# Will this change to a Trainium2 kernel pass its check?

The kernel runs 3 model parts in a row (siglip, confl, internlm) on the 8 cores of one Trainium2 chip. It is written with Tile and Bass and kept as a source tree under src/, which a build step joins into one file. The check builds it, runs it in the instruction-level simulator with the race detector on, and compares the outputs with a reference. The source before the change passes.

## The change

~~~diff
--- a/src/common/exchange.py
+++ b/src/common/exchange.py
@@ -5,6 +5,4 @@
     return nc.gpsimd.remote_dma_broadcast_einops(out, src, remote_sem=sem, local_sem=s.sent, rearrange="R (S i) u f -> S (R i) u f")
 def prepare(nc, s):
     nc.gpsimd.remote_sem_update_broadcast(s.hello, s.sent, release=[])
-def mark(nc, s, sem):
-    nc.gpsimd.remote_sem_update_broadcast(sem, s.sent, release=[])
 
--- a/src/common/sems.py
+++ b/src/common/sems.py
@@ -6,7 +6,7 @@
 cv_act sent norm_in2 kt_pe kt_act il_pe il_dve il_act il_sq fold_dve il_fold
 fold_pe fold_w fold_k hand_pe y_dve""".split()
 HALVES = ["own_pe", "own_dve", "own_act", "res_in"]
-REMOTE = ["gat0", "gat1", "sct00", "sct01", "sct10", "sct11", "conv", "yout0", "yout1", "yout2", "last", "free", "hello", "diag0", "diag1", "diag2", "diag3", "diag4"]
+REMOTE = ["gat0", "gat1", "sct00", "sct01", "sct10", "sct11", "conv", "yout0", "yout1", "yout2", "last", "free", "hello"]
 class Sems:
     def __init__(self, tc):
         for n in LOCAL:
--- a/src/confl/plan.py
+++ b/src/confl/plan.py
@@ -19,19 +19,17 @@
 def load(nc, a, stream, ins):
     g = lambda n: ins[f"confl_{n}"]
     put = lambda i, out, in_: stream.load(nc.sync, i, out, in_)
-    row = lambda n: put(ROW[n][0], a["brow"][:, ROW[n][1], 0:256], g(n).rearrange("(g w) -> g w", g=4))
     put(F1UP, a["cw_f1up"][:, :, :], rows(g("w_f1up"), 8))
     put(F1DOWN, a["cw_f1down"][:, :, :], rows(g("w_f1down"), 4))
     for i, n in enumerate("qkv"):
         put(WQ + i, a["cw_qkv"][:, i, :, :], rows(g(f"w_{n}"), 8))
     put(WO, a["cw_o"][:, :, :], rows(g("w_o"), 1))
+    put(PW2, a["cw_pw2"][:, :, :], rows(g("w_pw2"), 1))
+def load_rows(nc, a, stream, ins):
+    for n, (i, k) in ROW.items():
+        stream.load(nc.scalar, i, a["brow"][:, k, 0:256], ins[f"confl_{n}"].rearrange("(g w) -> g w", g=4))
     for i, n in enumerate(("cos", "sin")):
-        put(COS + i, a["cs"][:, i, :, :], g(n).rearrange("(p t) e -> p t e", t=4))
-    row("b_f1down")
-    row("b_o")
-    put(PW2, a["cw_pw2"][:, :, :], rows(g("w_pw2"), 1))
-    row("b_pw2")
-    row("b_f2down")
+        stream.load(nc.scalar, COS + i, a["cs"][:, i, :, :], ins[f"confl_{n}"].rearrange("(p t) e -> p t e", t=4))
 def load_gated(nc, a, s, ins, pid):
     for i in range(2):
         src = rows(ins["confl_w_pw1"], 8)[:, :, bass.ds(pid * 128 + 1024 * i, 128)]
@@ -39,7 +37,7 @@
 def norm_rows(nc, s, ins, rows):
     for i, n in enumerate(NORM):
         for j in range(2):
-            nc.sync.dma_start(out=rows[2 * i + j, :], in_=ins["confl_" + ("g_", "b_")[j] + n]).then_inc(s.row_in, 16)
+            nc.scalar.dma_start(out=rows[2 * i + j, :], in_=ins["confl_" + ("g_", "b_")[j] + n]).then_inc(s.row_in, 16)
 def norms(nc, a, s, rows):
     nc.sync.wait_ge(s.row_in, 160)
     for g in range(4):
--- a/src/prologue.py
+++ b/src/prologue.py
@@ -26,11 +26,14 @@
     nc.vector.tensor_copy(a["biasA"][:, :], ps[:, 0:9])
     nc.vector.tensor_copy(a["gainA"][:, :], ps[:, 9:18]).then_inc(s.col_dve, 1)
     return pid
+def small(nc, a, s, stream, ins, rows):
+    splan.load_rows(nc, a, stream, ins)
+    cplan.load_rows(nc, a, stream, ins)
+    cplan.norm_rows(nc, s, ins, rows)
+    splan.load_norm(nc, a, s, ins)
 def weights(nc, a, s, stream, ins, rows):
-    cplan.norm_rows(nc, s, ins, rows)
     nc.sync.wait_ge(s.gat[1], ARRIVE)
     splan.load_rest(nc, a, s, stream, ins)
-    splan.load_rows(nc, a, s, stream, ins)
     cplan.load(nc, a, stream, ins)
     cplan.norms(nc, a, s, rows)
 def later(nc, a, s, stream, ins):
--- a/src/schedule.py
+++ b/src/schedule.py
@@ -162,7 +162,8 @@
     done = {(s.fin, 1): [full[0][:, :]], (s.fin1, 1): [full[2][:, :]], (s.fin3, 1): [full[1][:, :]], (s.fin2, 1): a.listed(None, range(8)) + [norms[:, :]]}
     with tc.tile_critical(name="layers", done=done):
         pid = prologue.first(nc, a, s, stream, ins, vs, vc, vt)
-        start.run(nc, a, s, stream, a["vecS"][:, vs.col["b_q"] :], lambda: prologue.columns(nc, a, s, vs, vt, vc))
+        start.run(nc, a, s, stream, a["vecS"][:, vs.col["b_q"] :], lambda: prologue.columns(nc, a, s, vs, vt, vc),
+                  lambda: prologue.small(nc, a, s, stream, ins, norms[:, :]))
         prologue.weights(nc, a, s, stream, ins, norms[:, :])
         prologue.later(nc, a, s, stream, ins)
         blocks(nc, a, s, stream, ins, pid, vs, vc, vt, full)
@@ -175,7 +176,7 @@
         nc.scalar.wait_ge(s.yout2, 16 * 4)
         nc.scalar.wait_ge(s.il_dve, 13)
         nc.scalar.nop().then_inc(s.fin3, 1)
-        nc.gpsimd.wait_ge(s.sent, 16 * (1 + 5 + 24 + 14 + 16 + 4 + 4))
+        nc.gpsimd.wait_ge(s.sent, 16 * (1 + 24 + 14 + 16 + 4 + 4))
         nc.gpsimd.wait_ge(s.hello, 16)
         nc.gpsimd.wait_ge(s.last, 16 * 4)
         nc.gpsimd.nop().then_inc(s.fin2, 1)
--- a/src/siglip/attn.py
+++ b/src/siglip/attn.py
@@ -1,5 +1,4 @@
-from src.common import attention, exchange, mlp
-from src.confl import plan as cplan
+from src.common import attention, mlp
 from src.siglip import chain, plan
 from src.siglip.config import D, DH
 def run(nc, a, s, stream):
@@ -9,12 +8,6 @@
     mix = lambda hd, h: a["mixT"][0:DH, hd, h * 256 : h * 256 + 256]
     for sem in (s.qk_dve, s.qk_act, s.v_act, s.v_dve):
         nc.tensor.wait_ge(sem, 2)
-    for i, load in enumerate((plan.WO, plan.UP, plan.DOWN, cplan.F1UP, cplan.PW2)):
-        nc.gpsimd.wait_ge(*stream.at(load))
-        exchange.mark(nc, s, getattr(s, f"diag{i}"))
-    for i in range(5):
-        nc.gpsimd.wait_ge(getattr(s, f"diag{i}"), 16)
-        nc.gpsimd.drain()
     half0 = project(nc, a, s, stream, 0)
     attention.run(nc, a, s, 0, q, k, v, mix, lambda hd: a["qkvb"][0:DH, 4 + hd : 5 + hd], DH, 0, 5, {8: half0[0:3], 9: half0[3:6]})
     mlp.down(project(nc, a, s, stream, 1), {})
--- a/src/siglip/plan.py
+++ b/src/siglip/plan.py
@@ -16,12 +16,12 @@
     g = lambda n: ins[f"siglip_{n}"]
     for i, n in enumerate(("w_q", "w_k", "w_v")):
         stream.load(nc.scalar, WQ + i, a["sw_qkv"][:, i, :, :], rows(g(n), 9))
-def load_rows(nc, a, s, stream, ins):
-    g = lambda n: ins[f"siglip_{n}"]
+def load_rows(nc, a, stream, ins):
     for i, n in ((BO, "b_o"), (BD, "b_down")):
-        stream.load(nc.sync, i, a["brow"][:, i - BO, :], g(n).rearrange("(g w) -> g w", g=4))
+        stream.load(nc.scalar, i, a["brow"][:, i - BO, :], ins[f"siglip_{n}"].rearrange("(g w) -> g w", g=4))
+def load_norm(nc, a, s, ins):
     for i, n in enumerate(("g_m", "b_m")):
-        spread(nc.sync, a["normS"][:, i, :], g(n), s.norm_in)
+        spread(nc.gpsimd, a["normS"][:, i, :], ins[f"siglip_{n}"], s.norm_in)
 def load_rest(nc, a, s, stream, ins):
     g = lambda n: ins[f"siglip_{n}"]
     put = lambda i, out, in_: stream.load(nc.sync, i, out, in_)
--- a/src/siglip/start.py
+++ b/src/siglip/start.py
@@ -2,7 +2,7 @@
 from src.common.warm import warm
 from src.siglip import entry, qkv
 from src.siglip.config import W
-def run(nc, a, s, stream, cols, finish):
+def run(nc, a, s, stream, cols, finish, small):
     for h in range(2):
         entry.statistics(nc, a, s, h)
     for h in range(2):
@@ -13,6 +13,7 @@
         qkv.scale(nc, a, s, stream, 2 * h)
     qkv.clear(nc, a, s)
     qkv.scale_k(nc, a, s, stream)
+    small()
     for part in range(3):
         qkv.fold(nc, a, s, stream, part)
     finish()
~~~

## Review

The diff moves the row loads from nc.sync to nc.scalar and nc.gpsimd, the brow and cs loads through stream.load, and drops the five marks and drains in src/siglip/attn.py. How does Stream count its loads, per queue or in one order, and which lines wait through stream.at or need, brow, cs, normS, row_in or norm_in?

~~~text
$ grep -rnE 'class Stream|stream\.at|stream\.(need|wait)|"brow"|"cs"|"normS"|row_in|norm_in|brow|load_rows|load_norm' src
src/prologue.py:33:    splan.load_rows(nc, a, s, stream, ins)
src/internlm/mix.py:14:            t.wait_ge(*stream.at(plan.VAL[b // plan.KB]))
src/internlm/mix.py:21:    t.wait_ge(*stream.at(plan.WO))
src/internlm/qkv.py:12:        v.wait_ge(*stream.at(plan.W[2 * i + t]))
src/internlm/keys.py:6:    t.wait_ge(*stream.at(plan.KEY[c]))
src/common/stream.py:2:class Stream:
src/common/plan.py:19:                ("vecC", F, 128, 64), ("taps", F, 128, 17), ("brow", BF, 4, 8, 288), ("qkvb", F, 128, 6))
src/common/plan.py:36:    yield chain(67776, 86272, ("cs", BF, 128, 2, 4, 32), ("cexp", BF, 128, 8, 128), ("cosT", BF, 128, 512), ("sinT", BF, 128, 512),
src/common/plan.py:45:    yield chain(86272, 94464, ("normS", BF, 128, 2, 288), ("normL", BF, 128, 10, 256))
src/common/own.py:25:    t.matmul(ps, ones(a, h, k)[1][:, :], a["brow"][:, BIAS[k], 0:W], start=False, stop=False, skip_group_check=True)
src/common/sems.py:5:rot_act tab_pe tab_dve norm_in row_in glu_pe glu_act glu_dve cv_pe cv_dve cv_tr
src/common/sems.py:6:cv_act sent norm_in2 kt_pe kt_act il_pe il_dve il_act il_sq fold_dve il_fold
src/confl/ff.py:7:    mlp.up(nc, a, s, h, n, K, lambda c, m: cols[:, c, m, :], FF, ACT.Silu, lambda m: bias[:, m : m + 1], arrived, stream.at(load), hooks)
src/confl/ff.py:11:    mlp.down(mlp.steps(nc, a, s, h, pieces, D, lhs, FF, a[f"cw_{f}down"], ready, stream.at(load), (), later), hooks)
src/confl/tables.py:6:    v, cs, ident = nc.vector, a["cs"], a["ident"]
src/confl/tables.py:8:        v.wait_ge(*stream.at(plan.COS + i))
src/confl/tables.py:34:        nc.tensor.wait_ge(*stream.at(i))
src/confl/tables.py:35:    nc.vector.wait_ge(s.norm_in2, 64)
src/confl/attn.py:22:    return mlp.steps(nc, a, s, h, pieces, D, lhs, [128], a["cw_o"], [(s.at_x, outs + 2 * h + 2)], stream.at(plan.WO), (1, 3))
src/confl/plan.py:22:    row = lambda n: put(ROW[n][0], a["brow"][:, ROW[n][1], 0:256], g(n).rearrange("(g w) -> g w", g=4))
src/confl/plan.py:29:        put(COS + i, a["cs"][:, i, :, :], g(n).rearrange("(p t) e -> p t e", t=4))
src/confl/plan.py:42:            nc.sync.dma_start(out=rows[2 * i + j, :], in_=ins["confl_" + ("g_", "b_")[j] + n]).then_inc(s.row_in, 16)
src/confl/plan.py:44:    nc.sync.wait_ge(s.row_in, 160)
src/confl/plan.py:47:        nc.sync.dma_start(out=a["normL"][32 * g : 32 * g + 32, :, :], in_=src).then_inc(s.norm_in2, 16)
src/confl/conv.py:65:    mlp.down(mlp.steps(nc, a, s, h, pieces, D, lhs, [128], a["cw_pw2"], [(s.cv_act, 2 - h)], stream.at(plan.PW2), (1, 3)), hooks)
src/confl/qkv.py:15:        t.wait_ge(*stream.at(plan.WQ + i))
src/siglip/ff.py:9:    mlp.up(nc, a, s, h, 5 * h, K, w, FF, ACT.Gelu_apprx_tanh, lambda m: bias[0][:, m : m + 1] if m < 4 else bias[1][:, 0:1], 2, stream.at(plan.UP), hooks)
src/siglip/ff.py:13:    nc.tensor.wait_ge(*stream.at(plan.DOWN_T))
src/siglip/ff.py:14:    mlp.down(mlp.steps(nc, a, s, h, (12 + 6 * h, 4 + 6 * h, 8), D, lhs, FF, a["sw_down"], ready, stream.at(plan.DOWN)), hooks)
src/siglip/chain.py:6:        nc.tensor.wait_ge(*stream.at(load))
src/siglip/chain.py:7:    nc.vector.wait_ge(s.norm_in, 128)
src/siglip/chain.py:14:    own.normalize(nc, a, s, h, 0, W, a["normS"][:, 0, :], a["normS"][:, 1, :])
src/siglip/attn.py:13:        nc.gpsimd.wait_ge(*stream.at(load))
src/siglip/attn.py:26:    return mlp.steps(nc, a, s, h, (6 * h, 2 * h, 4 * h), D, lhs, [128, 128], a["sw_o"], ready, stream.at(plan.WO), (1, 2, 4, 5))
src/siglip/plan.py:19:def load_rows(nc, a, s, stream, ins):
src/siglip/plan.py:22:        stream.load(nc.sync, i, a["brow"][:, i - BO, :], g(n).rearrange("(g w) -> g w", g=4))
src/siglip/plan.py:24:        spread(nc.sync, a["normS"][:, i, :], g(n), s.norm_in)
src/siglip/qkv.py:17:    t.wait_ge(*stream.at(plan.WQ + part))
src/siglip/qkv.py:24:    nc.vector.wait_ge(*stream.at(plan.WQ + i))
src/siglip/qkv.py:29:    nc.scalar.wait_ge(*stream.at(plan.WK))
~~~

The grep listed the waits through stream.at and placed brow at src/common/plan.py:19 and cs at :36; it did not show how loads are counted. Does src/common/stream.py give each load its own semaphore, or a ring of semaphores whose target depends on order across queues?

~~~text
$ cat -n src/common/stream.py | sed -n '1,40p'
1	RING = 16
2	class Stream:
3	    def __init__(self, tc):
4	        self.ring, self.place = [tc.alloc_semaphore(f"load{i}") for i in range(RING)], {}
5	    def at(self, key):
6	        i = self.place[key]
7	        return self.ring[i % RING], 16 * (i // RING + 1)
8	    def load(self, eng, key, out, in_):
9	        assert key not in self.place, key
10	        i = self.place[key] = len(self.place)
11	        if i >= RING:
12	            eng.wait_ge(self.ring[i % RING], 16 * (i // RING))
13	        eng.dma_start(out=out, in_=in_).then_inc(self.ring[i % RING], 16)
~~~

Stream keeps 16 ring semaphores, numbers loads by call order across queues, and makes load i wait on its issuing engine for load i-16 (lines 8-13). What loads precede the row loads, with which numbers, what does load_rest hold, and what does spread add to norm_in?

~~~text
$ cat -n src/siglip/plan.py | sed -n '1,60p'
1	from src.common.vectors import spread
2	from src.siglip.config import DH
3	WQ, WK, WV, BO, BD, UP, DOWN, DOWN_T, WO = range(9)
4	FIRST = 2
5	def vectors(vec, ins):
6	    g = lambda n: ins[f"siglip_{n}"]
7	    for n in ("b_a", "g_a"):
8	        vec.add(n, g(n), 9)
9	    for n in ("b_q", "b_k", "b_v"):
10	        vec.add(n, g(n), 1, 2)
11	    vec.add("b_up", g("b_up")[0:512], 4)
12	    vec.add("b_up_t", g("b_up")[512:538])
13	def rows(w, k):
14	    return w.rearrange("(p c) n -> p c n", c=k)
15	def load(nc, a, stream, ins):
16	    g = lambda n: ins[f"siglip_{n}"]
17	    for i, n in enumerate(("w_q", "w_k", "w_v")):
18	        stream.load(nc.scalar, WQ + i, a["sw_qkv"][:, i, :, :], rows(g(n), 9))
19	def load_rows(nc, a, s, stream, ins):
20	    g = lambda n: ins[f"siglip_{n}"]
21	    for i, n in ((BO, "b_o"), (BD, "b_down")):
22	        stream.load(nc.sync, i, a["brow"][:, i - BO, :], g(n).rearrange("(g w) -> g w", g=4))
23	    for i, n in enumerate(("g_m", "b_m")):
24	        spread(nc.sync, a["normS"][:, i, :], g(n), s.norm_in)
25	def load_rest(nc, a, s, stream, ins):
26	    g = lambda n: ins[f"siglip_{n}"]
27	    put = lambda i, out, in_: stream.load(nc.sync, i, out, in_)
28	    nc.sync.wait_ge(s.zero, 1)
29	    put(WO, a["sw_o"][0:DH, :, :], g("w_o").rearrange("(h p) n -> p h n", p=DH))
30	    put(UP, a["sw_up"][:, :, :], rows(g("w_up"), 9))
31	    put(DOWN, a["sw_down"][:, 0:4, :], rows(g("w_down")[0:512, :], 4))
32	    put(DOWN_T, a["sw_down"][0:26, 4, :], g("w_down")[512:538, :])
~~~

The lines of src/common/stream.py gave the ring rule, but not the call order. In src/prologue.py, which loads and waits stand in first, weights and later on each queue, so that the number of each moved load and the place of row_in and norm_in can be worked out?

~~~text
$ cat -n src/prologue.py | sed -n '1,60p'
1	from src.common import consts, exchange, vectors
2	from src.common.exchange import ARRIVE
3	from src.confl import plan as cplan
4	from src.internlm import plan as iplan
5	from src.siglip import entry, qkv
6	from src.siglip import plan as splan
7	def first(nc, a, s, stream, ins, vs, vc, vt):
8	    pid = nc.scalar.partition_id()
9	    entry.load(nc, a, s, ins, pid)
10	    splan.vectors(vs, ins)
11	    vectors.load(nc.sync, vs, a["rowS"], s.vec_in, slice(splan.FIRST))
12	    splan.load(nc, a, stream, ins)
13	    consts.make(nc, a, s)
14	    exchange.prepare(nc, s)
15	    cplan.vectors(vc, vt, ins)
16	    iplan.vectors(vc, vt, ins)
17	    cplan.vectors_pid(vc, ins, pid)
18	    vectors.load(nc.sync, vs, a["rowS"], s.vec_in1, slice(splan.FIRST, None))
19	    vectors.load(nc.sync, vt, a["rowT"], s.vec_in3)
20	    vectors.load(nc.sync, vc, a["rowC"], s.vec_in2, slice(-cplan.PIDS))
21	    vectors.load(nc.scalar, vc, a["rowC"], s.vec_in2, slice(-cplan.PIDS, None))
22	    nc.tensor.wait_ge(s.con_dve, 1)
23	    ps = a.f32(7, vs.w)
24	    vectors.columns(nc, a, vs, a["rowS"], ps, (s.vec_in, 16 * splan.FIRST), s.vec_pe, slice(0, 18))
25	    nc.vector.wait_ge(s.vec_pe, 1)
26	    nc.vector.tensor_copy(a["biasA"][:, :], ps[:, 0:9])
27	    nc.vector.tensor_copy(a["gainA"][:, :], ps[:, 9:18]).then_inc(s.col_dve, 1)
28	    return pid
29	def weights(nc, a, s, stream, ins, rows):
30	    cplan.norm_rows(nc, s, ins, rows)
31	    nc.sync.wait_ge(s.gat[1], ARRIVE)
32	    splan.load_rest(nc, a, s, stream, ins)
33	    splan.load_rows(nc, a, s, stream, ins)
34	    cplan.load(nc, a, stream, ins)
35	    cplan.norms(nc, a, s, rows)
36	def later(nc, a, s, stream, ins):
37	    wait = lambda sem, n: nc.sync.wait_ge(sem, ARRIVE * n)
38	    nc.sync.wait_ge(s.vec_pe, 4)
39	    wait(s.gat[1], 2)
40	    iplan.keys(nc, a, stream, ins, range(1))
41	    wait(s.sct[0][1], 2)
42	    iplan.keys(nc, a, stream, ins, range(1, 4))
43	    wait(s.sct[1][1], 2)
44	    iplan.values(nc, a, stream, ins, 0, 2)
45	    wait(s.sct[0][1], 3)
46	    iplan.keys(nc, a, stream, ins, range(4, 6))
47	    wait(s.sct[1][1], 3)
48	    iplan.values(nc, a, stream, ins, 2, 3)
49	    iplan.keys(nc, a, stream, ins, range(6, 7))
50	    wait(s.gat[1], 4)
51	    iplan.values(nc, a, stream, ins, 4, 6)
52	    cplan.load_last(nc, a, stream, ins, cplan.F2UP)
53	    wait(s.sct[1][1], 4)
54	    cplan.load_last(nc, a, stream, ins, cplan.F2DOWN)
55	    wait(s.gat[1], 5)
56	    iplan.weights(nc, a, stream, ins, range(1))
57	    iplan.keys(nc, a, stream, ins, range(7, 8))
58	    wait(s.conv, 1)
59	    iplan.weights(nc, a, stream, ins, range(1, 3))
60	    wait(s.sct[1][1], 5)
~~~

The printed lines put WQ, WK, WV at numbers 0 to 2, and prologue.py:31-33 held every siglip row load behind gat[1]; spread itself was not shown. From the brow, cs and normS lines found earlier in src/common/plan.py: who shares their bytes before that point, and is any of them still live when the early loads start?

~~~text
$ cat -n src/common/plan.py | sed -n '1,75p'
1	from concourse import mybir
2	BF, F = mybir.dt.bfloat16, mybir.dt.float32
3	SLAB = 208896
4	def chain(o, end, *items):
5	    out = {}
6	    for name, dtype, *shape in items:
7	        n = 4 if dtype == F else 2
8	        for s in shape[1:]:
9	            n *= s
10	        out[name] = (o, shape, dtype)
11	        o += -(-n // 32) * 32
12	    assert o <= end, (items[0][0], o, end)
13	    return out
14	def constants():
15	    yield chain(0, 2176, ("ident", BF, 128, 128), ("sel", BF, 128, 2, 32), ("gsum", F, 128, 128), ("selg", BF, 4, 128),
16	                ("perm", BF, 128, 128), ("fold", F, 128, 32), ("ident32", F, 128, 128), ("junk", F, 128, 8), ("ones", F, 128, 1))
17	    yield chain(208352, 208896, ("ones1", F, 1, 128), ("eps", F, 1, 2, 2))
18	    yield chain(2176, 11072, ("biasA", BF, 128, 9), ("gainA", F, 128, 9), ("vecS", F, 128, 64),
19	                ("vecC", F, 128, 64), ("taps", F, 128, 17), ("brow", BF, 4, 8, 288), ("qkvb", F, 128, 6))
20	def owner():
21	    both = lambda name, dtype, n: ((name + "0", dtype, 128, n), (name + "1", dtype, 128, n))
22	    yield chain(11072, 22528, ("xown", F, 128, 2, 288), *both("xn", BF, 288), *both("tmp", F, 288),
23	                *both("hsend", BF, 288), ("st", F, 128, 2, 6), ("mv", F, 128, 2, 2), ("tot", F, 128, 2, 4), ("nw", F, 128, 2, 8),
24	                *both("y0_", BF, 288), *both("y1_", BF, 256), ("y2", BF, 128, 256),
25	                ("selh", BF, 128, 2, 32), ("selgh", BF, 4, 128))
26	def exchange():
27	    both = lambda name, *shape: ((name + "0", BF, *shape), (name + "1", BF, *shape))
28	    yield chain(22528, 55296, *both("hall", 128, 8, 288), *both("part", 128, 2, 1152), *both("recv", 128, 2, 1152), *both("hid", 128, 5, 256))
29	    yield chain(50176, 55296, ("y2all", BF, 128, 8, 256))
30	    yield chain(31744, 40960, ("h1", BF, 128, 9, 512))
31	    yield chain(50176, 55296, ("x64", BF, 64, 1152))
32	def scratch():
33	    yield chain(55296, 67776, ("qT", BF, 128, 2, 512), ("kT", BF, 128, 2, 512), ("V", BF, 128, 4, 144), ("P", BF, 128, 3, 512),
34	                ("PT", BF, 128, 2, 512), ("mixT", BF, 128, 2, 512), ("sm", F, 128, 4, 4))
35	    yield chain(55296, 67776, ("rowS", BF, 1, 5632))
36	    yield chain(67776, 86272, ("cs", BF, 128, 2, 4, 32), ("cexp", BF, 128, 8, 128), ("cosT", BF, 128, 512), ("sinT", BF, 128, 512),
37	                ("swap", BF, 128, 128), ("diag", BF, 128, 15, 128), ("uT", BF, 128, 526), ("qraw", BF, 128, 512), ("kraw", BF, 128, 512),
38	                ("vraw", BF, 128, 2, 256), ("rt", F, 128, 2, 256), ("sig", F, 128, 2, 256), ("cst", F, 128, 4, 6), ("cmv", F, 128, 4, 2),
39	                ("csq", F, 128, 2, 4), ("ctot", F, 128, 2, 4), ("cstall", F, 128, 8, 8), ("cn", BF, 128, 4, 128))
40	    yield chain(68288, 70336, ("inverse", BF, 128, 3, 128))
41	    yield chain(67776, 86272, ("it1", F, 128, 256), ("it2", F, 128, 128), ("rot", F, 128, 128), ("prod", F, 128, 256), ("vT", BF, 128, 128),
42	                ("vN", BF, 128, 128), ("qI", BF, 128, 128, 2), ("sT", F, 128, 256), ("im", F, 128, 4), ("isum", F, 128, 8),
43	                ("iP", F, 128, 2, 128), ("iPb", BF, 128, 2, 128), ("idiag", BF, 128, 2, 128), ("iPT", BF, 128, 128, 2), ("mixI", BF, 128, 256))
44	def weights():
45	    yield chain(86272, 94464, ("normS", BF, 128, 2, 288), ("normL", BF, 128, 10, 256))
46	    yield chain(94880, 128480, ("sw_qkv", BF, 128, 3, 9, 144), ("sw_o", BF, 128, 2, 1152), ("sw_up", BF, 128, 9, 538), ("sw_down", BF, 128, 5, 1152))
47	    yield chain(94464, 102656, ("v0", BF, 128, 32, 128))
48	    yield chain(102656, 110848, ("v1", BF, 128, 32, 128))
49	    yield chain(112096, 128480, ("v2", BF, 128, 32, 128), ("v3", BF, 128, 32, 128))
50	    yield chain(128480, 175584, ("cw_f1up", BF, 128, 8, 512), ("cw_f1down", BF, 128, 4, 1024), ("cw_qkv", BF, 128, 3, 8, 128), ("cw_o", BF, 128, 1, 1024),
51	                ("cw_pw1", BF, 128, 2, 8, 128), ("cw_pw2", BF, 128, 1, 1024), ("cw_f2up", BF, 128, 8, 512), ("cw_f2down", BF, 128, 4, 1024))
52	    yield chain(128480, 144864, ("iw_qkv", BF, 128, 16, 512))
53	    yield chain(144864, 153056, ("iw_o", BF, 128, 2, 2048))
54	    yield chain(175584, SLAB, ("kTc", BF, 128, 128, 128))
55	    yield chain(191968, 208352, ("rowT", BF, 1, 2048), ("sg_qkv", BF, 128, 3, 9, 144))
56	    yield chain(175584, 191968, ("rowC", BF, 1, 4096))
57	def tables():
58	    for part in (constants, owner, exchange, scratch, weights):
59	        yield from part()
~~~

src/common/plan.py:18-19, 36 and 45 give brow, cs and normS byte ranges; cs shares 67776 with it1 (line 41). The dropped marks added to sent, and gpsimd waited on their five semaphores across cores. Which lines write it1, prod, normL, wait on sent or hello or zero, wait on gpsimd, clear tiles, or define spread, diag or release?

~~~text
$ grep -rnE 's\.sent|s\.hello|s\.zero|s\.free|release=|ARRIVE =|gpsimd|diag[0-4]|def spread|"it1"|"it2"|start\.run|exchange\.mark|mark\(' src
src/schedule.py:131:    nc.gpsimd.wait_ge(s.gat[1], 112)
src/schedule.py:165:        start.run(nc, a, s, stream, a["vecS"][:, vs.col["b_q"] :], lambda: prologue.columns(nc, a, s, vs, vt, vc))
src/schedule.py:172:        nc.gpsimd.wait_ge(s.y_dve, 4)
src/schedule.py:178:        nc.gpsimd.wait_ge(s.sent, 16 * (1 + 5 + 24 + 14 + 16 + 4 + 4))
src/schedule.py:179:        nc.gpsimd.wait_ge(s.hello, 16)
src/schedule.py:180:        nc.gpsimd.wait_ge(s.last, 16 * 4)
src/schedule.py:181:        nc.gpsimd.nop().then_inc(s.fin2, 1)
src/internlm/mix.py:31:        nc.gpsimd.wait_ge(sem, count + n // 2)
src/internlm/mix.py:34:    sem, rounds = ((s.sct[1][0], 7), (s.sct[1][1], 7), (s.conv, 2), (s.free, 1))[n]
src/internlm/mix.py:49:        nc.gpsimd.wait_ge(s.il_dve, 10 + g)
src/internlm/spread.py:25:    nc.gpsimd.wait_ge(s.il_dve, 1)
src/internlm/qkv.py:46:    turn(nc, a, by_group(a.f32(0, 2 * B)), by_group(a["it1"][:, :]), q).then_inc(s.il_dve, 1)
src/internlm/qkv.py:48:    turn(nc, a, a.f32(1, B), a["it2"][:, 0:B], a["rot"][:, :])
src/common/outputs.py:6:        nc.gpsimd.remote_dma_broadcast_einops(out, part, remote_sem=sem, local_sem=s.sent, repeat="R u i w -> S R u i w")
src/common/outputs.py:9:    nc.gpsimd.remote_dma_broadcast_einops(every, part, remote_sem=sem, local_sem=s.sent, repeat="R q i w -> S (R i) q w")
src/common/mlp.py:53:    nc.gpsimd.wait_ge(s.dn_act, copies[0])
src/common/mlp.py:54:    nc.gpsimd.wait_ge(s.dn_dve, copies[1])
src/common/consts.py:6:    p, v = nc.gpsimd, nc.vector
src/common/plan.py:41:    yield chain(67776, 86272, ("it1", F, 128, 256), ("it2", F, 128, 128), ("rot", F, 128, 128), ("prod", F, 128, 256), ("vT", BF, 128, 128),
src/common/vectors.py:28:def spread(eng, out, ap, sem):
src/common/own.py:73:    nc.gpsimd.wait_ge(s.own_dve[h], 2 * k + 4)
src/common/own.py:76:        nc.gpsimd.wait_ge(s.gat[h], ARRIVE * (k + 2))
src/common/attention.py:26:    eng = nc.vector if last else nc.gpsimd
src/common/exchange.py:1:ARRIVE = 16
src/common/exchange.py:3:    return nc.gpsimd.remote_dma_broadcast_einops(out, src, remote_sem=sem, local_sem=s.sent, repeat="R p f -> S p R f")
src/common/exchange.py:5:    return nc.gpsimd.remote_dma_broadcast_einops(out, src, remote_sem=sem, local_sem=s.sent, rearrange="R (S i) u f -> S (R i) u f")
src/common/exchange.py:7:    nc.gpsimd.remote_sem_update_broadcast(s.hello, s.sent, release=[])
src/common/exchange.py:8:def mark(nc, s, sem):
src/common/exchange.py:9:    nc.gpsimd.remote_sem_update_broadcast(sem, s.sent, release=[])
src/common/sems.py:9:REMOTE = ["gat0", "gat1", "sct00", "sct01", "sct10", "sct11", "conv", "yout0", "yout1", "yout2", "last", "free", "hello", "diag0", "diag1", "diag2", "diag3", "diag4"]
src/confl/conv.py:41:    nc.gpsimd.wait_ge(s.cst_dve, 1)
src/siglip/attn.py:13:        nc.gpsimd.wait_ge(*stream.at(load))
src/siglip/attn.py:14:        exchange.mark(nc, s, getattr(s, f"diag{i}"))
src/siglip/attn.py:16:        nc.gpsimd.wait_ge(getattr(s, f"diag{i}"), 16)
src/siglip/attn.py:17:        nc.gpsimd.drain()
src/siglip/plan.py:28:    nc.sync.wait_ge(s.zero, 1)
src/siglip/qkv.py:11:        x = nc.gpsimd.memset(a[n][64:128, :, :], 0.0)
src/siglip/qkv.py:12:        n in ("sw_o", "mixT") and x.then_inc(s.zero, 1)
src/siglip/qkv.py:51:        eng.wait_ge(s.zero, 2)
~~~

The grep showed gpsimd waits at mlp.py:53-54, own.py:73-76 and the memsets at siglip/qkv.py:11, and s.zero waited only at plan.py:28 and qkv.py:51. Without the five marks and drains, gpsimd no longer waits in src/siglip/attn.py for those five loads and marks. In src/common/mlp.py, what do steps wait on before reading weights, and before sending part?

~~~text
$ cat -n src/common/mlp.py | sed -n '1,65p'
1	from concourse import mybir
2	from src.common import exchange, tokens
3	from src.common.exchange import ARRIVE
4	ACT = mybir.ActivationFunctionType
5	def up(nc, a, s, h, n, K, w, sizes, func, bias, arrived, loaded, hooks):
6	    t, hall, hid = nc.tensor, a[f"hall{h}"], a[f"hid{h}"]
7	    t.wait_ge(s.gat[h], ARRIVE * arrived)
8	    t.wait_ge(*loaded)
9	    for m, rows in enumerate(sizes):
10	        ps = a.f32((n + m) % 2, 256)
11	        if n + m > 1:
12	            t.wait_ge(s.up_act, n + m - 1)
13	        for c in range(K):
14	            i = t.matmul(ps[0:rows, :], w(c, m), tokens.half(hall, c), start=c == 0, stop=c == K - 1)
15	        i.then_inc(s.up_pe, 1)
16	        nc.scalar.wait_ge(s.up_pe, n + m + 1)
17	        nc.scalar.activation(hid[0:rows, m, :], ps[0:rows, :], func, bias=bias(m)[0:rows, 0:1]).then_inc(s.up_act, 1)
18	        hooks.get(m, lambda: None)()
19	def pieces(D):
20	    return [(u, lo, min(512, D - lo)) for u in range(2) for lo in range(0, D, 512)]
21	def steps(nc, a, s, h, n, D, lhs, sizes, w, ready, loaded, dve=(), later=None):
22	    t, part, count = nc.tensor, a[f"part{h}"], len(pieces(D)) // 2
23	    def copied(q):
24	        mine = sum(p in dve for p in range(q))
25	        return n[1] + q - mine, n[2] + mine
26	    def step(q, u, lo, cols):
27	        if q == 0:
28	            t.wait_ge(*loaded)
29	            t.wait_ge(s.dn_act, n[1])
30	            t.wait_ge(s.dn_dve, n[2])
31	        ps, on_dve = a.f32(2 + q % 2, cols), q in dve
32	        if q > 1:
33	            before = copied(q - 1)
34	            t.wait_ge(*((s.dn_dve, before[1]) if q - 2 in dve else (s.dn_act, before[0])))
35	        for m, rows in enumerate(sizes):
36	            if q == 0 or (u == 1 and lo == 0):
37	                t.wait_ge(*ready[m] if q == 0 else ready[-1])
38	            i = t.matmul(ps, lhs(m, u), w[0:rows, m, lo : lo + cols], start=m == 0, stop=m == len(sizes) - 1)
39	        i.then_inc(s.dn_pe, 1)
40	        eng = nc.vector if on_dve else nc.scalar
41	        eng.wait_ge(s.dn_pe, n[0] + q + 1)
42	        out = part[:, u, lo : lo + cols]
43	        (eng.tensor_copy(out, ps) if on_dve else eng.copy(out, ps)).then_inc(s.dn_dve if on_dve else s.dn_act, 1)
44	        if q % count == count - 1:
45	            send = lambda: scatter(nc, a, s, h, u, D, copied(q + 1))
46	            send() if later is None else later.append(send)
47	    return [lambda q=q, p=p: step(q, *p) for q, p in enumerate(pieces(D))]
48	def down(todo, hooks):
49	    for q, step in enumerate(todo):
50	        step()
51	        hooks.get(q, lambda: None)()
52	def scatter(nc, a, s, h, u, D, copies):
53	    nc.gpsimd.wait_ge(s.dn_act, copies[0])
54	    nc.gpsimd.wait_ge(s.dn_dve, copies[1])
55	    exchange.scatter(nc, s, a[f"recv{h}"][:, u : u + 1, 0:D], a[f"part{h}"][:, u : u + 1, 0:D], s.sct[h][u])
~~~

mlp.py:28-30 makes PE wait for its weight load and the copies of earlier steps before the first matmul, and lines 53-55 hold the scatter for the copies of this call; brow is not waited for in these lines. Does siglip/chain.py, which waits at lines 6 and 7, cover BO, BD and normS before own work, and in what order do attn and ff run?

~~~text
$ cat -n src/siglip/chain.py | sed -n '1,40p'
1	from src.common import own
2	from src.siglip import plan
3	from src.siglip.config import W
4	def loaded(nc, s, stream):
5	    for load in (plan.BO, plan.BD):
6	        nc.tensor.wait_ge(*stream.at(load))
7	    nc.vector.wait_ge(s.norm_in, 128)
8	def collect(nc, a, s, h):
9	    own.seed(nc, a, s, h, 0, W)
10	    own.total(nc, a, s, h, 0, W)
11	    own.update(nc, a, s, h, 0, W)
12	def settle(nc, a, s, h):
13	    own.average(nc, a, s, h, 0)
14	    own.normalize(nc, a, s, h, 0, W, a["normS"][:, 0, :], a["normS"][:, 1, :])
~~~

siglip/chain.py:5-7 makes PE wait for BO and BD and DVE for norm_in 128, so those moved loads keep a reader-side wait. src/confl/tables.py waits for COS + i at line 8 and another list at 34: which keys does line 34 cover, and what stands before the reads of cs?

~~~text
$ cat -n src/confl/tables.py | sed -n '1,45p'
1	from concourse import mybir
2	from src.confl import plan
3	from src.confl.config import TAPS
4	ALU = mybir.AluOpType
5	def expand(nc, a, s, stream, taps):
6	    v, cs, ident = nc.vector, a["cs"], a["ident"]
7	    for i in range(2):
8	        v.wait_ge(*stream.at(plan.COS + i))
9	        for t in range(4):
10	            e = a["cexp"][:, 4 * i + t, :].rearrange("p (h z e) -> p h z e", h=2, z=2)
11	            src = cs[:, i, t, :].unsqueeze(1).broadcast_to([128, 2, 32])
12	            v.tensor_scalar(e[:, :, 0, :], src, -1.0 if i else 1.0, None, ALU.mult)
13	            x = v.tensor_copy(e[:, :, 1, :], src)
14	    x.then_inc(s.tab_dve, 1)
15	    sw = a["swap"][:, :].rearrange("p (b z e) -> p b z e", b=2, z=2)
16	    idv = ident[:, :].rearrange("p (b z e) -> p b z e", b=2, z=2)
17	    for z in range(2):
18	        v.tensor_copy(sw[:, :, z, :], idv[:, :, 1 - z, :])
19	    for j in range(TAPS):
20	        v.tensor_scalar(a["diag"][:, j, :], ident[:, :], taps[:, j : j + 1], None, ALU.mult)
21	    v.memset(a["uT"][:, :], 0.0).then_inc(s.tab_dve, 1)
22	def turn(nc, a, s):
23	    t, v = nc.tensor, nc.vector
24	    t.wait_ge(s.tab_dve, 1)
25	    for n in range(8):
26	        x = t.transpose(a.b16(7)[:, n * 128 : n * 128 + 128], a["cexp"][:, n, :], a["ident"][:, :])
27	    x.then_inc(s.tab_pe, 1)
28	    v.wait_ge(s.tab_pe, 1)
29	    for i, dst in enumerate((a["cosT"], a["sinT"])):
30	        x = v.tensor_copy(dst[:, :].rearrange("e (p t) -> e t p", t=4), a.b16(7)[:, 512 * i : 512 * i + 512].rearrange("e (t p) -> e t p", t=4))
31	    x.then_inc(s.tab_dve, 1)
32	def loaded(nc, s, stream):
33	    for i, _ in plan.ROW.values():
34	        nc.tensor.wait_ge(*stream.at(i))
35	    nc.vector.wait_ge(s.norm_in2, 64)
~~~

tables.py:33-34 covers every key of plan.ROW on PE, and line 8 covers COS and SIN; lines 10-20 write cexp, swap and diag, of which cexp lies over inverse (src/common/plan.py:36 and 40). Where are expand and loaded called, who reads or writes inverse and h1, and where are gat, gather and scatter first sent or awaited?

~~~text
$ grep -rnE 'expand\(|"inverse"|"h1"|"x64"|exchange\.(gather|scatter)|def gather|loaded\(nc|s\.gat\b|recv|sattn|attn\.run|chain\.collect|load_gated' src
src/prologue.py:31:    nc.sync.wait_ge(s.gat[1], ARRIVE)
src/prologue.py:39:    wait(s.gat[1], 2)
src/prologue.py:50:    wait(s.gat[1], 4)
src/prologue.py:55:    wait(s.gat[1], 5)
src/schedule.py:13:from src.siglip import attn as sattn
src/schedule.py:23:    got = lambda h, k, factor, seeded=False: chain.collect(nc, a, s, h, k, factor, seeded)
src/schedule.py:28:    sattn.run(nc, a, s, stream)
src/schedule.py:33:    schain.collect(nc, a, s, 1)
src/schedule.py:40:    cplan.load_gated(nc, a, s, ins, pid)
src/schedule.py:41:    tables.loaded(nc, s, stream)
src/schedule.py:42:    tables.expand(nc, a, s, stream, a["taps"])
src/schedule.py:74:    attn.run(nc, a, s, stream, 8, 4, (32, 24, 8), 3)
src/schedule.py:131:    nc.gpsimd.wait_ge(s.gat[1], 112)
src/internlm/mix.py:32:        exchange.scatter(nc, s, flat(a["recv1"])[:, cols].unsqueeze(1), part[:, cols].unsqueeze(1), arrival(s, n)[0])
src/internlm/mix.py:39:    t, ps, recv, y2 = nc.tensor, a.f32(6, 256), flat(a["recv1"]), a["y2"]
src/internlm/mix.py:45:            x = t.matmul(ps[rows, :], a["sel"][:, z, :], recv[:, (2 * g + z) * 256 : (2 * g + z) * 256 + 256], start=False, stop=z == 1, skip_group_check=True)
src/internlm/spread.py:26:    exchange.gather(nc, s, a["hall1"][:, :, 0:256], a["hsend1"][:, 0:256], s.gat[1])
src/internlm/qkv.py:25:    t.wait_ge(s.gat[1], ARRIVE * arrived)
src/common/mlp.py:7:    t.wait_ge(s.gat[h], ARRIVE * arrived)
src/common/mlp.py:55:    exchange.scatter(nc, s, a[f"recv{h}"][:, u : u + 1, 0:D], a[f"part{h}"][:, u : u + 1, 0:D], s.sct[h][u])
src/common/plan.py:28:    yield chain(22528, 55296, *both("hall", 128, 8, 288), *both("part", 128, 2, 1152), *both("recv", 128, 2, 1152), *both("hid", 128, 5, 256))
src/common/plan.py:30:    yield chain(31744, 40960, ("h1", BF, 128, 9, 512))
src/common/plan.py:31:    yield chain(50176, 55296, ("x64", BF, 64, 1152))
src/common/plan.py:40:    yield chain(68288, 70336, ("inverse", BF, 128, 3, 128))
src/common/own.py:27:    t, ps, recv, sel = nc.tensor, a.f32(BANK + h, W), a[f"recv{h}"], ones(a, h, k)[0]
src/common/own.py:31:            i = t.matmul(ps[32 * g : 32 * g + 32, :], sel[:, u, :], recv[:, u, g * W : g * W + W], start=False, stop=u == 1, skip_group_check=True)
src/common/own.py:74:    exchange.gather(nc, s, a[f"hall{h}"][:, :, 0:W], a[f"hsend{h}"][:, 0:W], s.gat[h])
src/common/own.py:76:        nc.gpsimd.wait_ge(s.gat[h], ARRIVE * (k + 2))
src/common/attention.py:34:    eng.tensor_scalar(a["inverse"][:, i % 3, :], a["ident"][:, :], sm[:, 2:3], None, ALU.mult).then_inc(s.at_p, 1)
src/common/attention.py:41:        x = t.matmul(ps[:, c * 128 : c * 128 + 128], P[:, c * 128 : c * 128 + 128], a["inverse"][:, i % 3, :], start=True, stop=True, skip_group_check=True)
src/common/exchange.py:2:def gather(nc, s, out, src, sem):
src/confl/tables.py:5:def expand(nc, a, s, stream, taps):
src/confl/tables.py:32:def loaded(nc, s, stream):
src/confl/attn.py:19:    chain.collect(nc, a, s, 0, k0, 1.0, True)
src/confl/plan.py:35:def load_gated(nc, a, s, ins, pid):
src/confl/conv.py:14:    t.wait_ge(s.gat[h], ARRIVE * arrived)
src/confl/conv.py:42:    exchange.gather(nc, s, a["cstall"][:, :, :], mv[:, :, :].rearrange("p t z -> p (t z)"), s.conv)
src/confl/qkv.py:13:    t.wait_ge(s.gat[h], ARRIVE * arrived)
src/siglip/chain.py:4:def loaded(nc, s, stream):
src/siglip/attn.py:21:    chain.loaded(nc, s, stream)
(47 lines in all)
~~~

expand is called at schedule.py:42 after sattn.run at 28, and inverse lies above cs; the last 7 of the 47 lines were not printed. The grep of siglip/qkv.py:11 showed memsets on gpsimd. Which tiles does clear write, what do scale and scale_k put on scalar ahead of small, and do they touch recv, brow, cs or normS?

~~~text
$ cat -n src/siglip/qkv.py | sed -n '1,60p'
1	from concourse import mybir
2	from src.common import tokens
3	from src.common.exchange import ARRIVE
4	from src.siglip import plan
5	from src.siglip.config import DH, HEADS, K, QKV, SCALE
6	ALU = mybir.AluOpType
7	ACT = mybir.ActivationFunctionType
8	BANKS = (4, 7, 5, 6)
9	def clear(nc, a, s):
10	    for n in ("sw_o", "qT", "kT", "mixT"):
11	        x = nc.gpsimd.memset(a[n][64:128, :, :], 0.0)
12	        n in ("sw_o", "mixT") and x.then_inc(s.zero, 1)
13	FOLD = 3
14	def fold(nc, a, s, stream, part):
15	    t, w, ps, bias = nc.tensor, a["sw_qkv"], a.f32(FOLD, 6), a["biasA"]
16	    t.wait_ge(s.col_dve, 1)
17	    t.wait_ge(*stream.at(plan.WQ + part))
18	    for hd in range(HEADS):
19	        out = ps[0:DH, 2 * part + hd : 2 * part + hd + 1]
20	        for c in range(K):
21	            x = t.matmul(out, w[:, part, c, hd * DH : hd * DH + DH], bias[:, c : c + 1], start=c == 0, stop=c == K - 1, skip_group_check=True)
22	    part == 2 and x.then_inc(s.fold_pe, 1)
23	def scale(nc, a, s, stream, i):
24	    nc.vector.wait_ge(*stream.at(plan.WQ + i))
25	    gain = a["gainA"][:, :].unsqueeze(2).broadcast_to([128, K, QKV])
26	    nc.vector.tensor_tensor(a["sg_qkv"][:, i, :, :], a["sw_qkv"][:, i, :, :], gain, ALU.mult).then_inc(s.fold_w, 1)
27	def scale_k(nc, a, s, stream):
28	    nc.scalar.wait_ge(s.col_dve, 1)
29	    nc.scalar.wait_ge(*stream.at(plan.WK))
30	    for c in range(K):
31	        x = nc.scalar.activation(a["sg_qkv"][:, 1, c, :], a["sw_qkv"][:, 1, c, :], ACT.Copy, scale=a["gainA"][:, c : c + 1])
32	    x.then_inc(s.fold_k, 1)
33	def biases(nc, a, s, cols):
34	    nc.vector.wait_ge(s.fold_pe, 1)
35	    nc.vector.tensor_tensor(a["qkvb"][0:DH, :], a.f32(FOLD, 6)[0:DH, :], cols[0:DH, 0:6], ALU.add).then_inc(s.fold_dve, 1)
36	def keys(nc, a, s, h):
37	    t, hall, w = nc.tensor, a[f"hall{h}"], a["sg_qkv"]
38	    t.wait_ge(s.gat[h], ARRIVE)
39	    for g in range(4):
40	        i, hd = g // 2, g % 2
41	        t.wait_ge(*((s.fold_w, 1), (s.fold_k, 1))[i])
42	        if g == 3 and h == 0:
43	            t.wait_ge(s.own_dve[1], 2)
44	        ps = a.f32(BANKS[g])[0:DH, h * 256 : h * 256 + 256]
45	        for c in range(K):
46	            x = t.matmul(ps, w[:, i, c, hd * DH : hd * DH + DH], tokens.half(hall, c), start=c == 0, stop=c == K - 1, skip_group_check=True)
47	        x.then_inc(s.qk_pe, 1)
48	def keep(nc, a, s):
49	    nc.vector.wait_ge(s.fold_dve, 1)
50	    for eng in (nc.vector, nc.scalar, nc.tensor):
51	        eng.wait_ge(s.zero, 2)
52	    for g in range(4):
53	        i, hd = g // 2, g % 2
54	        ps, b = a.f32(BANKS[g])[0:DH, :], a["qkvb"][0:DH, g : g + 1]
55	        if i:
56	            nc.scalar.wait_ge(s.fold_dve, 1)
57	            nc.scalar.wait_ge(s.qk_pe, 5 + g)
58	            nc.scalar.activation(a["kT"][0:DH, hd, :], ps, ACT.Identity, bias=b).then_inc(s.qk_act, 1)
59	        else:
60	            nc.vector.wait_ge(s.qk_pe, 5 + g)
~~~

clear writes sw_o, qT, kT and mixT, none of the moved tiles, and scalar waits col_dve and WK before small. Open: gpsimd work after the removed barrier (attention.py:26, 34), spread from gpsimd (vectors.py:28), and the gather at own.py:73-76. Which waits guard each in src/common?

~~~text
$ grep -rnE 'eng\.|eng =|gpsimd|s\.gat|s\.sct|at_p|at_x|at_m|at_s|at_act|at_dve|def (spread|run|update|total|seed|send|gather|scatter)|own_dve' src/common
src/common/outputs.py:1:def send(nc, s, full, src, h, sem):
src/common/outputs.py:6:        nc.gpsimd.remote_dma_broadcast_einops(out, part, remote_sem=sem, local_sem=s.sent, repeat="R u i w -> S R u i w")
src/common/outputs.py:7:def send_blocks(nc, s, every, src, sem):
src/common/outputs.py:9:    nc.gpsimd.remote_dma_broadcast_einops(every, part, remote_sem=sem, local_sem=s.sent, repeat="R q i w -> S (R i) q w")
src/common/outputs.py:12:    eng.dma_start(out=view(out), in_=view(full))
src/common/stream.py:12:            eng.wait_ge(self.ring[i % RING], 16 * (i // RING))
src/common/stream.py:13:        eng.dma_start(out=out, in_=in_).then_inc(self.ring[i % RING], 16)
src/common/mlp.py:7:    t.wait_ge(s.gat[h], ARRIVE * arrived)
src/common/mlp.py:40:        eng = nc.vector if on_dve else nc.scalar
src/common/mlp.py:41:        eng.wait_ge(s.dn_pe, n[0] + q + 1)
src/common/mlp.py:43:        (eng.tensor_copy(out, ps) if on_dve else eng.copy(out, ps)).then_inc(s.dn_dve if on_dve else s.dn_act, 1)
src/common/mlp.py:52:def scatter(nc, a, s, h, u, D, copies):
src/common/mlp.py:53:    nc.gpsimd.wait_ge(s.dn_act, copies[0])
src/common/mlp.py:54:    nc.gpsimd.wait_ge(s.dn_dve, copies[1])
src/common/mlp.py:55:    exchange.scatter(nc, s, a[f"recv{h}"][:, u : u + 1, 0:D], a[f"part{h}"][:, u : u + 1, 0:D], s.sct[h][u])
src/common/consts.py:6:    p, v = nc.gpsimd, nc.vector
src/common/vectors.py:16:        eng.dma_start(out=row[:, lo : lo + n], in_=ap.rearrange("(r n) -> r n", r=1)).then_inc(sem, 16)
src/common/vectors.py:28:def spread(eng, out, ap, sem):
src/common/vectors.py:32:        eng.dma_start(out=out[32 * g : 32 * g + 32, :], in_=row.broadcast_to([32, W])).then_inc(sem, 16)
src/common/own.py:18:def seed(nc, a, s, h, k, W):
src/common/own.py:20:    t.wait_ge(s.own_dve[h], 2 * k + 2)
src/common/own.py:26:def total(nc, a, s, h, k, W):
src/common/own.py:29:        t.wait_ge(s.sct[h][u], ARRIVE * (k + 1))
src/common/own.py:40:def update(nc, a, s, h, k, W, factor=1.0):
src/common/own.py:49:    v.scalar_tensor_tensor(mv[:, 1:2], mv[:, 0:1], mv[:, 0:1], mv[:, 1:2], ALU.mult, ALU.add).then_inc(s.own_dve[h], 1)
src/common/own.py:51:    nc.tensor.wait_ge(s.own_dve[h], 2 * k + 3)
src/common/own.py:68:    v.transpose(a[f"hsend{h}"][:, 0:W].rearrange("p (c t) -> p c t", c=K), xn.rearrange("p (q c) -> p c q", c=K)).then_inc(s.own_dve[h], 1)
src/common/own.py:70:    nc.scalar.wait_ge(s.own_dve[h], 2 * k + 4)
src/common/own.py:73:    nc.gpsimd.wait_ge(s.own_dve[h], 2 * k + 4)
src/common/own.py:74:    exchange.gather(nc, s, a[f"hall{h}"][:, :, 0:W], a[f"hsend{h}"][:, 0:W], s.gat[h])
src/common/own.py:76:        nc.gpsimd.wait_ge(s.gat[h], ARRIVE * (k + 2))
src/common/attention.py:12:    nc.tensor.matmul(a.f32(SCORES[i % 3]), q(i % 2, i // 2), k(i % 2), start=True, stop=True).then_inc(s.at_s, 1)
src/common/attention.py:14:    nc.vector.wait_ge(s.at_s, n + i + 1)
src/common/attention.py:15:    nc.vector.tensor_reduce(a["sm"][:, i % 4, 0:1], a.f32(SCORES[i % 3]), AX.X, ALU.max, negate=True).then_inc(s.at_m, 1)
src/common/attention.py:18:    nc.scalar.wait_ge(s.at_m, n + i + 1)
src/common/attention.py:26:    eng = nc.vector if last else nc.gpsimd
src/common/attention.py:28:        eng.drain()
src/common/attention.py:29:        eng.wait_ge(s.at_p, n + i)
src/common/attention.py:31:        eng.wait_ge(s.at_r, n + i + 1)
src/common/attention.py:33:        eng.wait_ge(s.at_t, n + i - 2)
(53 lines in all)
~~~

The attention lines show at_p, at_r and at_t waits on its chosen engine, spread gives four increments of 16 a call, and the gather waits for own_dve; the rest of attention.py was not shown. Does the check agree that no moved load or removed barrier opens a hazard?

## Verdict

1. The change issues brow, cs, norm rows on scalar and normS on gpsimd before the gat[1] wait, and drops five cross-core marks. 2. Memory: brow and normS have their own ranges (common/plan.py:18-19, 45). cs is 2*4*32*2 = 512 bytes at 67776, ending at 68288 where inverse begins (line 40); it1 at 67776 belongs to internlm/qkv.py:46, likely much later. clear touches none of them (siglip/qkv.py:10). 3. Readers: siglip/chain.py:5-7 waits for BO, BD and norm_in 128 (2 slices of normS * 4 * 16, vectors.py:32); tables.py:8 and 33-34 cover COS, SIN and ROW. 4. Ring: BO is now number 3 and the moved loads end at 10, below 16, so scalar does not wait in stream.py:12. Sync load 19 waits for load 3, already issued. No cycle or mixed count appears. 5. Marks: weight readers keep their own waits (mlp.py:8 and 28, siglip/ff.py:13). Scatter waits for copies (mlp.py:53-54); own.py:29 needs sct arrivals before the gather at 73-74, likely ordering the remote hall overwrite after the key reads of qkv.py:38-46. recv shares no bytes in plan.py:28-31. 6. The final sent count loses exactly the five marks. 7. The heaviest risk is the removed barrier; src/siglip/entry.py and parts of attention.py remain unread and open, but the exchange likely orders itself. It comes out as a pass.

Forecast: passes.

## The check

~~~text
tile_stack_siglip_confl_internlm.py: 41 modules, 1515 lines
Relative error of output 0 in the simulator: 3.650e-03
Relative error of output 1 in the simulator: 4.978e-03
Relative error of output 2 in the simulator: 6.475e-03
1 passed
~~~

## What the pass rests on

The check passed with relative errors of 3.650e-03, 4.978e-03 and 6.475e-03, so no moved load or dropped mark failed. The printed grep shows norm_in awaited at siglip/chain.py:7. Does the check report a race on normS once that DVE wait is taken away?

The change starts the normS loads from the gpsimd queue before the gat[1] wait, so their safety rests on the DVE wait for norm_in 128 at siglip/chain.py:7: 2 slices of normS, 4 copies each, 16 an increment. It guards the DVE read of normS that settle passes to own.normalize at chain.py:14. Without it no printed line orders those DMA writes before that read: norm_in is the semaphore they increment, no other printed wait names it, and the change drops the gpsimd drains printed in src/siglip/attn.py. The race detector should likely stop the run on normS.

~~~diff
--- a/src/siglip/chain.py
+++ b/src/siglip/chain.py
@@ -4,7 +4,7 @@
 def loaded(nc, s, stream):
     for load in (plan.BO, plan.BD):
         nc.tensor.wait_ge(*stream.at(load))
-    nc.vector.wait_ge(s.norm_in, 128)
+    pass
 def collect(nc, a, s, h):
     own.seed(nc, a, s, h, 0, W)
     own.total(nc, a, s, h, 0, W)
~~~

A data race: RaceCondition between a gpsimd-queue DMA write of normS and the DVE read in own.normalize, likely on several workers, even if the bytes arrive long before the read.

~~~text
tile_stack_siglip_confl_internlm.py: 41 modules, 1515 lines
E   concourse.bass_interp.WorkerRaceCondition: Worker process crashed during simulation: 1 (exit code 1), 2 (exit code 1), 5 (exit code 1), 8 (exit code 1)
E   Worker 1 raised bass_rust.RaceCondition: Single-core race (core 0)
E   READ(timed_kernel/normS_183) without proper synchronization with prior op WRITE(timed_kernel/normS_183) that updates norm_in to 16, but this READ only waited on norm_in >= 0. The prior op is SDMA packets on SWDGE queue 0 (qPoolDynamic) engines 0,1,2,3,4,5,6,7,8,9,10,11,12,13,14,15 (#0 on engine 0).
E   Prior Instruction I-387 :  PL DMACopy out=[dt.bfloat16@timed_kernel/normS_183_set:[[576, 32], [1, 288]]] in=[dt.bfloat16@siglip_g_m_set:[[0, 32], [1, 288]]] queue=qPoolDynamic mode=Copy oob_is_err=True cce_op=AluOpType.bypass single_packet=False ant_dge_precooked=False  update:S[norm_in]+=16 layer=timed_kernel
E   Current Instruction I-1106 : DVE TensorScalarPtr out=[dt.float32@timed_kernel/tmp0_115_set:[[288, 128], [1, 288]]] in=[dt.float32@timed_kernel/xown_112_set:[[576, 128], [1, 288]], dt.float32@bank5_set+500:[[512, 128], [1, 1]], dt.bfloat16@timed_kernel/normS_183_set:[[576, 128], [1, 288]]] op0=AluOpType.subtract reverse0=False op1=AluOpType.mult reverse1=False apply_transpose=False is_tensor_scalar_addr=False is_scalar_tensor_tensor=True is_tensor_tensor_scan=False negate_second_output=False  layer=timed_kernel
E   Prior WRITE AP: PhysicalAccessPattern(ap=[[576, 32], [1, 288]], offset=0, dtype=dt.bfloat16, dynamic_ap_info=None, memref='timed_kernel/normS_183', memsetref='timed_kernel/normS_183_set', shape_register=None, bass_ap=None)
E   Current READ AP: PhysicalAccessPattern(ap=[[576, 128], [1, 288]], offset=0, dtype=dt.bfloat16, dynamic_ap_info=None, memref='timed_kernel/normS_183', memsetref='timed_kernel/normS_183_set', shape_register=None, bass_ap=None)
E   Shadow view of prior WRITE:457
E   Shadow view of current READ:759
E   Prior Instruction Traceback:
E     File "test_sim_stack_siglip_confl_internlm.py", line 1161, in test_tile_stack_siglip_confl_internlm
E       _rtest()
E     File "test_sim_stack_siglip_confl_internlm.py", line 867, in test_tile_stack_siglip_confl_internlm
E       _ret = tile_stack_siglip_confl_internlm_kernel(tc, ins, outs)
E     File "src/main.py:6, in tile_stack_siglip_confl_internlm_kernel
E       schedule__run(tc, ins, outs)
E     File "src/schedule.py:165, in schedule__run
E       siglip_start__run(nc, a, s, stream, a["vecS"][:, vs.col["b_q"] :], lambda: prologue__columns(nc, a, s, vs, vt, vc),
E     File "src/siglip/start.py:16, in siglip_start__run
E       small()
E     File "src/schedule.py:166, in <lambda>
E       lambda: prologue__small(nc, a, s, stream, ins, norms[:, :]))
E     File "src/prologue.py:33, in prologue__small
E       siglip_plan__load_norm(nc, a, s, ins)
E     File "src/siglip/plan.py:24, in siglip_plan__load_norm
E       common_vectors__spread(nc.gpsimd, a["normS"][:, i, :], ins[f"siglip_{n}"], s.norm_in)
E     File "src/common/vectors.py:32, in common_vectors__spread
E       eng.dma_start(out=out[32 * g : 32 * g + 32, :], in_=row.broadcast_to([32, W])).then_inc(sem, 16)
E   Current Instruction Traceback:
E     File "test_sim_stack_siglip_confl_internlm.py", line 1161, in test_tile_stack_siglip_confl_internlm
E       _rtest()
E     File "test_sim_stack_siglip_confl_internlm.py", line 867, in test_tile_stack_siglip_confl_internlm
E       _ret = tile_stack_siglip_confl_internlm_kernel(tc, ins, outs)
E     File "src/main.py:6, in tile_stack_siglip_confl_internlm_kernel
E       schedule__run(tc, ins, outs)
E     File "src/schedule.py:169, in schedule__run
E       schedule__blocks(nc, a, s, stream, ins, pid, vs, vc, vt, full)
E     File "src/schedule.py:31, in schedule__blocks
E       siglip_chain__settle(nc, a, s, 0)
E     File "src/siglip/chain.py:14, in siglip_chain__settle
...
E     File "src/common/own.py:61, in common_own__normalize
E       v.scalar_tensor_tensor(tmp, common_own__place(a, h, k, W), mean, gain, common_own__ALU.subtract, common_own__ALU.mult)
E   caused by RuntimeError: in instruction I-1106: OpDebugInfo(OpDebugInfoData { op_name: None, tensorizer_id: None, filename: Some("tile_stack_siglip_confl_internlm.py"), lineno: Some(325), bass_funcname: Some("common_own__normalize"), kernel_name: Some("test_tile_stack_siglip_confl_internlm:timed_kernel"), 
E   (The other workers' errors are in this exception's `raised`, and on stderr.)
1 failed
~~~

## Why

The change issues the normS copies from the gpsimd queue, through small() in src/siglip/start.py, but DVE still waits for norm_in 128 at src/siglip/chain.py:7 before own.normalize reads normS. With that wait the changed kernel passed; without it worker 1 raised RaceCondition: the DVE read had waited only on norm_in >= 0, while a prior SWDGE write updates norm_in to 16. That run isolates the normS wait alone. BO, BD, COS, SIN and the ROW keys keep their waits in chain.py:5-6 and tables.py:8 and 33-34, but no run removed those, and none isolates why dropping the five diag marks is safe. In these runs, normS held where DVE waited for the full count of its copies, whether sync (before the change) or gpsimd issued them, and failed where that wait was gone.

Read before the verdict: src/common/stream.py:1-40, src/siglip/plan.py:1-60, src/prologue.py:1-60, src/common/plan.py:1-75, src/common/mlp.py:1-65, src/siglip/chain.py:1-40, src/confl/tables.py:1-45, src/siglip/qkv.py:1-60.
